# Will this change to a Trainium2 kernel pass its check?

The kernel runs 3 model parts in a row (fastc, vitl, phimoe) on the 8 cores of one Trainium2 chip. It is written with Tile and Bass and kept as a source tree under src/, which a build step joins into one file. The check builds it, runs it in the instruction-level simulator with the race detector on, and compares the outputs with a reference. The source before the change passes.

## The change

~~~diff
--- a/src/common/memory.py
+++ b/src/common/memory.py
@@ -20,7 +20,6 @@
     "fc_n_mv": (18112, "start", "out"),
     "fc_n_rstd": (18144, "start", "out"),
     "fc_n_xn0": (18176, "start", "out"),
-    "fc_n_aside": (32736, "start", "out"),
     "fc_n_xn1": (19200, "start", "out"),
     "fc_mask": (32704, "start", "conv"),
     "fc_xin0": (32768, "start", "ffn1"),
@@ -70,7 +69,6 @@
     "vl_qT": (43008, "ffn2", "vattend"),
     "vl_kT": (47104, "ffn2", "vattend"),
     "vl_cols": (209152, "ffn2", "project"),
-    "fc_cscratch": (3072, "ffn2", "out"),
     "vl_gain": (209920, "ffn2", "ffn2"),
     "vl_bv2": (210240, "ffn2", "enter"),
     "fc_cT0": (16064, "out", "enter"),
@@ -99,7 +97,7 @@
     "vl_n_stats": (37888, "project", "project"),
     "vl_n_mv": (27648, "project", "project"),
     "vl_n_rstd": (27680, "project", "project"),
-    "vl_n_aside": (27712, "project", "project"),
+    "vl_shift": (27712, "project", "project"),
     "vl_n_xn0": (38016, "project", "project"),
     "vl_hT": (40096, "project", "pattend"),
     "ph_last_send": (59392, "project", "mlp"),
--- a/src/common/norms.py
+++ b/src/common/norms.py
@@ -8,56 +8,30 @@
         self.mv = at(name + "_mv", [128, groups, 2], F32)
         self.rstd = at(name + "_rstd", [128, groups], F32)
         self.xn = [at(f"{name}_xn{g}", [128, width], BF16) for g in range(groups)]
-        self.aside = at(name + "_aside", [128, 4], F32)
     def clear(self, m):
-        m.pool.did(m.nc.gpsimd.memset(self.aside[:, :], 1.0))
         return m.pool.did(m.nc.gpsimd.memset(self.mv[:, :, :], 1.0))
     def part(self, m, g, c, x, ready):
         m.dve.wait(ready)
         self.last = m.dve.did(m.nc.vector.bn_stats(out=self.stats[self.p, g, c, :], in_=x))
-    def measure(self, m, g, eps, for_act=False):
+    def measure(self, m, g, eps):
         nc, dve, pool, p = m.nc, m.dve, m.pool, self.p
         dve.wait(self.last)
-        mean = dve.did(nc.vector.bn_aggr(out=self.mv[p, g, :], in_=self.stats[p, g, :, :]))
-        dve.wait(mean)
-        ready = dve.did(nc.vector.tensor_scalar(self.mv[p, g, 1:2], self.mv[p, g, 1:2], eps, None, ALU.add))
-        if for_act:
-            pool.wait(mean)
-            pool.did(nc.gpsimd.tensor_scalar(self.aside[:, 0:1], self.mv[:, g, 0:1], -1.0, None, ALU.mult))
-        pool.wait(ready)
-        t = pool.did(nc.gpsimd.tensor_tensor(self.rstd[:, g : g + 1], self.mv[:, g, 1:2], m.const.half[:, 0:1], ALU.pow))
-        if for_act:
-            pool.wait(t)
-            t = pool.did(nc.gpsimd.tensor_tensor(self.aside[:, 1:2], self.aside[:, 0:1], self.rstd[:, g : g + 1], ALU.mult))
-        return t
-    def apply_by_act(self, m, g, x, root):
-        m.act.wait(root)
-        p = self.p
-        return m.act.did(m.nc.scalar.activation(out=self.xn[g][p, :], in_=x, func=ACT.Identity, scale=self.rstd[p, g : g + 1], bias=self.aside[p, 1:2]))
-    def norm_by_act(self, m, g, x, eps, ready, scratch):
-        nc, act, pool, p, s = m.nc, m.act, m.pool, self.p, self.aside
-        n = self.width
-        act.wait(ready)
-        act.wait(act.did(nc.scalar.activation(out=scratch, in_=x, func=ACT.Identity, accum_out=s[p, 2:3])))
-        act.wait(act.did(nc.scalar.mul(s[p, 0:1], s[p, 2:3], -1.0 / n)))
-        pool.wait(act.did(nc.scalar.activation(out=scratch, in_=x, func=ACT.Square, bias=s[p, 0:1], accum_out=s[p, 3:4])))
-        pool.wait(pool.did(nc.gpsimd.tensor_scalar(self.mv[:, g, 1:2], s[:, 3:4], 1.0 / n, eps, ALU.mult, ALU.add)))
-        pool.wait(pool.did(nc.gpsimd.tensor_tensor(self.rstd[:, g : g + 1], self.mv[:, g, 1:2], m.const.half[:, 0:1], ALU.pow)))
-        return self.apply_by_act(m, g, x, pool.did(nc.gpsimd.tensor_tensor(s[:, 1:2], s[:, 0:1], self.rstd[:, g : g + 1], ALU.mult)))
+        dve.wait(dve.did(nc.vector.bn_aggr(out=self.mv[p, g, :], in_=self.stats[p, g, :, :])))
+        pool.wait(dve.did(nc.vector.tensor_scalar(self.mv[p, g, 1:2], self.mv[p, g, 1:2], eps, None, ALU.add)))
+        return pool.did(nc.gpsimd.tensor_tensor(self.rstd[:, g : g + 1], self.mv[:, g, 1:2], m.const.half[:, 0:1], ALU.pow))
     def rows_of(self, g):
         return self.mv[self.p, g, 0:1], self.rstd[self.p, g : g + 1]
     def apply(self, m, g, x, eps, root=None):
         m.dve.wait(root or self.measure(m, g, eps))
         return m.dve.did(m.nc.vector.tensor_scalar(self.xn[g][self.p, :], x, *self.rows_of(g), ALU.subtract, ALU.mult))
-    def by_both(self, m, x, eps):
-        (mean, root), p = self.rows_of(0), self.p
-        ready = self.measure(m, 0, eps, for_act=True)
-        m.dve.wait(ready)
-        m.act.wait(ready)
+    def by_both(self, m, x, eps, shift):
+        mean, root = self.rows_of(0)
+        m.dve.wait(self.measure(m, 0, eps))
+        m.act.wait(m.dve.did(m.nc.vector.scalar_tensor_tensor(shift[self.p, :], mean, -1.0, root, ALU.mult, ALU.mult)))
         for ps, cols in x[1:]:
-            second = m.dve.did(m.nc.vector.tensor_scalar(self.xn[0][p, cols], ps, mean, root, ALU.subtract, ALU.mult))
+            second = m.dve.did(m.nc.vector.tensor_scalar(self.xn[0][self.p, cols], ps, mean, root, ALU.subtract, ALU.mult))
         ps, cols = x[0]
-        first = m.act.did(m.nc.scalar.activation(out=self.xn[0][p, cols], in_=ps, func=ACT.Identity, scale=root, bias=self.aside[p, 1:2]))
+        first = m.act.did(m.nc.scalar.activation(out=self.xn[0][self.p, cols], in_=ps, func=ACT.Identity, scale=root, bias=shift[self.p, :]))
         return first, second
     def norm(self, m, g, x, eps, ready):
         self.part(m, g, 0, x, ready)
@@ -65,15 +39,13 @@
     def norm_both(self, m, made, eps):
         x0, t = made[0]()
         self.part(m, 0, 0, x0, t)
-        root = self.measure(m, 0, eps, for_act=True)
+        root = self.measure(m, 0, eps)
         x1, t1 = made[1]()
-        first = self.apply_by_act(m, 0, x0, root)
+        first = self.apply(m, 0, x0, eps, root)
         self.part(m, 1, 0, x1, t1)
         return [first, self.apply(m, 1, x1, eps)]
     def own(self):
         return [self.stats, self.mv, self.rstd]
-    def act_own(self):
-        return [self.rstd, self.aside]
 def in_turn(tiles, alone=False):
     half = tiles // 2
     return list(range(tiles)) if alone else [k for j in range(half) for k in (half + j, j)]
--- a/src/fastc/conv.py
+++ b/src/fastc/conv.py
@@ -92,8 +92,8 @@
         done.at(pe.now(), f.hT)
         stay_warm(m, 4, bank=2)
         done.pe = [f.mix_got, m.const.ident, m.const.pick, f.rows, f.pw1, f.diag, f.pw2, *m.arena.pairs[0:3]]
-        done.act = [f.late.cols, f.x, *s.act_own(), m.arena.pairs[2]]
+        done.act = [f.late.cols]
         done.dve = [f.x, *s.own(), f.late.cols, f.mask, m.arena.pairs[2]]
-        done.pool = [*s.act_own(), s.mv, m.const.half]
+        done.pool = [s.rstd, s.mv, m.const.half]
         done.at(zero, f.u)
 
--- a/src/fastc/ffn.py
+++ b/src/fastc/ffn.py
@@ -6,7 +6,7 @@
 from src.fastc.config import GROUPS, HIDDEN, ROWS
 def add_bias(m, out, rows, r, n):
     return m.nc.tensor.matmul(out, lhsT=rows[:, :], rhs=m.const.ident[:, r : r + 1].to_broadcast([128, n]), start=False, stop=True)
-def up_tiles(m, f, up, tag, hT, banks):
+def up_tiles(m, f, up, tag, hT, banks, among):
     nc, pe, act, ticks = m.nc, m.pe, m.act, []
     for t in range(16):
         b, w, c = banks.take(), up[t * len(up) // 16], (t // 4 * 512 + t % 4) % (HIDDEN // len(up))
@@ -17,8 +17,10 @@
         act.wait(pe.did(last))
         ticks.append(act.did(nc.scalar.activation(out=f.hid[:, :, t, :], in_=ps, func=ACT.Silu, bias=f.b_up(tag, t))))
         banks.give(b, ticks[t])
+        if t == 7:
+            among()
     return ticks
-def ffn(m, f, x, tag, up, down, meanwhile, tail, warm, now=(0, 1)):
+def ffn(m, f, x, tag, up, down, meanwhile, tail, warm):
     nc, pe, act, s = m.nc, m.pe, m.act, f.norm
     rows, columns = 16 // len(down), f.early if tag == "f1" else f.late
     row, at = f.row("b_" + tag + "down")
@@ -32,35 +34,37 @@
             keep_warm(m, 3 if g else warm, 3)
             hT.append(turner.scaled(f.hT[:, g, :, :], 4, lambda k: f.cols("g_" + tag, k), lambda k: f.cols("b_" + tag, k), alone=g == 0))
         meanwhile.emit()
-        hid = up_tiles(m, f, up, tag, hT, Banks(m, (0, 1, 2, 3)))
+        hid = up_tiles(m, f, up, tag, hT, Banks(m, (0, 1, 2, 3)), meanwhile.among)
         meanwhile.later(hid[1])
         done.at(pe.now(), f.hT, m.arena.pairs[0], m.arena.pairs[1])
         done.at(act.now(), m.arena.pairs[0], m.arena.pairs[1])
+        made = []
         for g in range(GROUPS):
             ps = m.arena.bank(4 + g)[0:ROWS, :]
             add_row(m, ps, row, at, ROWS)
             for k in range(16):
                 pe.wait(hid[k])
                 last = nc.tensor.matmul(ps, lhsT=f.hid[:, g, k, :], rhs=down[k // rows][:, k % rows, :], start=False, stop=k == 15)
-            made = pe.did(last)
-            if g in now:
-                join(m, f, done, x, g, made, tail)
-            if g == 0:
-                meanwhile.between()
+            made.append(pe.did(last))
+        joins = [lambda g=g: join(m, f, done, x, g, made[g]) for g in range(GROUPS)]
+        tail(done, joins, meanwhile.between)
         meanwhile.end()
         done.pe += [*up, *down, f.rows, m.const.ident, m.const.pick, f.hid, m.arena.pairs[2]]
         done.act += [columns.cols, f.hid, f.b_ups]
         done.dve += [f.x, *s.own(), columns.cols]
         done.pool += [s.rstd, s.mv, m.const.half]
         meanwhile.last(done)
-def join(m, f, done, x, g, made, tail):
+def join(m, f, done, x, g, made):
     m.dve.wait(made)
     old, home = (x[g][:, :], x[g]) if isinstance(x, list) else (x[:, g, :], x)
     t = m.dve.did(m.nc.vector.scalar_tensor_tensor(f.x[:, g, :], m.arena.bank(4 + g)[0:ROWS, :], 0.5, old, ALU.mult, ALU.add))
     done.at(t, m.arena.pairs[2], home)
-    tail(done, g, t)
+    return t
 def then_norm(m, f, eps):
-    def tail(done, g, tick):
-        done.at(f.norm.norm(m, g, f.x[:, g, :], eps, tick), f.norm.xn[g])
+    def tail(done, joins, between):
+        for g in range(GROUPS):
+            done.at(f.norm.norm(m, g, f.x[:, g, :], eps, joins[g]()), f.norm.xn[g])
+            if g == 0:
+                between()
     return tail
 
--- a/src/fastc/final.py
+++ b/src/fastc/final.py
@@ -3,22 +3,21 @@
 from src.common.names import ALU
 from src.common.warm import keep_warm
 from src.fastc.config import EPS, HALO, ROWS
-from src.fastc.ffn import join
 from src.vitl.config import EPS as NEXT_EPS
+def out(m, f, g, tick):
+    nc, dve = m.nc, m.dve
+    f.norm.part(m, g, 0, f.x[:, g, :], tick)
+    dve.wait(f.norm.measure(m, g, EPS))
+    mean, root = f.norm.rows_of(g)
+    dve.wait(dve.did(nc.vector.scalar_tensor_tensor(f.x[:, g, :], f.x[:, g, :], mean, f.bc["g_out"][:, :], ALU.subtract, ALU.mult)))
+    made = dve.did(nc.vector.scalar_tensor_tensor(f.y0[g][:, :], f.x[:, g, :], root, f.bc["b_out"][:, :], ALU.mult, ALU.add))
+    f.norm.part(m, g, 0, f.y0[g][:, :], made)
+    return f.norm.measure(m, g, NEXT_EPS)
 def then_out(m, f):
-    nc, dve = m.nc, m.dve
-    def tail(done, g, tick):
-        f.norm.part(m, g, 0, f.x[:, g, :], tick)
-        dve.wait(f.norm.measure(m, g, EPS))
-        mean, root = f.norm.rows_of(g)
-        dve.wait(dve.did(nc.vector.scalar_tensor_tensor(f.x[:, g, :], f.x[:, g, :], mean, f.bc["g_out"][:, :], ALU.subtract, ALU.mult)))
-        made = dve.did(nc.vector.scalar_tensor_tensor(f.y0[g][:, :], f.x[:, g, :], root, f.bc["b_out"][:, :], ALU.mult, ALU.add))
-        done.at(made, f.y0[g], *f.bc.values())
-        if g == 0:
-            t = f.norm.norm_by_act(m, g, f.y0[g][:, :], NEXT_EPS, made, f.cscratch[:, :])
-            done.at(t, f.norm.xn[g], f.y0[g], f.cscratch, *f.norm.act_own())
-        else:
-            done.at(f.norm.norm(m, g, f.y0[g][:, :], NEXT_EPS, made), f.norm.xn[g], f.y0[g])
+    def tail(done, joins, between):
+        root = out(m, f, 0, joins[0]())
+        joins[1]()
+        done.at(f.norm.apply(m, 0, f.y0[0][:, :], NEXT_EPS, root), f.norm.xn[0], f.y0[0], *f.bc.values())
     return tail
 def turn_out(m, f, g):
     with section(m, "turn_out") as done:
@@ -33,8 +32,9 @@
         done.act = [f.cT[g], m.arena.pairs[3]]
 def second_group(m, f):
     with section(m, "second_group") as done:
-        join(m, f, done, f.x, 1, None, then_out(m, f))
-        done.dve = [f.x, *f.norm.own()]
+        root = out(m, f, 1, None)
+        done.at(f.norm.apply(m, 1, f.y0[1][:, :], NEXT_EPS, root), f.norm.xn[1], f.y0[1])
+        done.dve = [f.x, *f.bc.values(), *f.norm.own()]
         done.pool = [f.norm.rstd, f.norm.mv, m.const.half]
 def to_next(f, v, g):
     return to_all(v.c_all[g][:, :, :, :].rearrange("p r k t -> p r (k t)"), f.cT[g][:, :, :].rearrange("p k t -> p (k t)"), "R p f -> S p R f")
--- a/src/fastc/start.py
+++ b/src/fastc/start.py
@@ -58,7 +58,7 @@
             done.at(pool.did(nc.gpsimd.memset(x[:, :], 0.0)), x)
         m.const.make_rest(m, done)
         done.at(pool.did(nc.gpsimd.memset(f.mix_got[:, :, :], 0.0)), f.mix_got)
-        done.at(cleared, f.norm.mv, f.norm.aside)
+        done.at(cleared, f.norm.mv)
     with section(m, "first_norm") as done:
         act.did(nc.scalar.activation(out=f.rinv[:, 0:1], in_=m.const.half[0:ROWS, 0:1], func=ACT.Silu))
         keep_warm(m, 6)
@@ -67,9 +67,9 @@
         keep_warm(m, 3)
         pe.did(nc.tensor.matmul(m.arena.bank(0)[:, 0:128], lhsT=m.const.ident[:, :], rhs=m.const.ident[:, :], start=True, stop=True))
         done.pe = [m.const.ident, m.const.pick, m.arena.pairs[0]]
-        done.act = [m.const.half, f.rinv, f.xin[0], *f.norm.act_own()]
+        done.act = [m.const.half, f.rinv]
         done.dve = [*f.xin, *f.norm.own()]
-        done.pool = [m.const.half, f.norm.mv, *f.norm.act_own()]
+        done.pool = [m.const.half, f.norm.mv, f.norm.rstd]
 class Meanwhile:
     def __init__(self, m, f):
         self.m, self.f = m, f
@@ -87,8 +87,15 @@
             dve.did(nc.vector.tensor_copy(out=f.rot[a : a + 32, a + 32 : a + 64], in_=m.const.ident[a : a + 32, a : a + 32]))
             dve.did(nc.vector.tensor_copy(out=f.rot[a + 32 : a + 64, a : a + 32], in_=m.const.minus[a + 32 : a + 64, a + 32 : a + 64]))
         self.made = dve.now()
+    def among(self):
+        m, f = self.m, self.f
+        self.taps = f.taps.turn(m, 4, (("taps", 0, 36, 0.5),))
+        m.dve.wait(self.taps)
+        diagonals(m, f, 0, 2)
+        self.made = m.dve.now()
     def later(self, tick):
         m, f, nc, act = self.m, self.f, self.m.nc, self.m.act
+        m.pe.wait(self.taps)
         for j in range(2):
             for g in range(2):
                 self.trig = act.did(nc.scalar.copy(out=f.trig[:, j, g, :, :], in_=f.angles[:, j, g, :].unsqueeze(1).to_broadcast([80, 4, 32])))
@@ -110,17 +117,16 @@
         act.did(nc.scalar.copy(out=f.trigT[:, :, :].rearrange("p j t -> p (j t)"), in_=m.arena.bank16(1)[:, 0 : 2 * OWN]))
     def last(self, done):
         f, m = self.f, self.m
-        done.pe += [f.early.rows, f.up_rows, f.late.rows, f.trig]
+        done.pe += [f.early.rows, f.up_rows, f.taps.rows, f.late.rows, f.trig]
         done.at(self.wqk, f.wqk, f.wq, f.wk)
         done.act += [f.early.cols, m.arena.pairs[2], f.trig, f.angles, f.late.cols, f.trigT, m.arena.pairs[0]]
-        done.at(self.made, m.const.ident, m.const.minus, f.rot, f.qT, f.kT, f.V)
-def diagonals(m, f):
-    nc, dve = m.nc, m.dve
+        done.at(self.made, f.diag, f.taps.cols, m.const.ident, m.const.minus, f.rot, f.qT, f.kT, f.V)
+def diagonals(m, f, first, n):
+    for k in range(first, first + n):
+        for j in range(TAPS):
+            m.dve.did(m.nc.vector.tensor_scalar(f.diag[:, k, j, :], m.const.ident[:, :], f.taps("taps", 4 * j + k), None, ALU.mult))
+def other_diagonals(m, f):
     with section(m, "diagonals") as done:
-        dve.wait(f.taps.turn(m, 4, (("taps", 0, 36, 0.5),)))
-        for k in range(4):
-            for j in range(TAPS):
-                dve.did(nc.vector.tensor_scalar(f.diag[:, k, j, :], m.const.ident[:, :], f.taps("taps", 4 * j + k), None, ALU.mult))
-        done.pe = [f.taps.rows, m.const.ident, m.arena.pairs[2]]
-        done.dve = [f.diag, f.taps.cols, m.const.ident, m.arena.pairs[2]]
+        diagonals(m, f, 2, 2)
+        done.dve = [f.diag, f.taps.cols, m.const.ident]
 
--- a/src/fastc/state.py
+++ b/src/fastc/state.py
@@ -44,7 +44,6 @@
         self.gate = at("fc_gate", [128, 4, WINDOW], F32)
         self.u = at("fc_u", [128, 4, 224], BF16)
         self.y0 = [at(f"fc_y0{j}", [ROWS, 512], BF16) for j in range(2)]
-        self.cscratch = at("fc_cscratch", [ROWS, 512], BF16)
         self.cT = [at(f"fc_cT{j}", [128, 4, 80], BF16) for j in range(2)]
         add = stream.add
         self.f1up = [add(f"f1up{j}", 0, 8192 * j, v("w_f1up")[:, 1024 * j : 1024 * j + 1024]) for j in range(2)]
--- a/src/schedule.py
+++ b/src/schedule.py
@@ -7,7 +7,7 @@
 from src.fastc.ffn import ffn, then_norm
 from src.fastc.final import second_group, then_out, to_next, to_rows, turn_out
 from src.fastc.qkv import queries_keys, to_heads, values, values_to_heads
-from src.fastc.start import Meanwhile, diagonals, load_small, start
+from src.fastc.start import Meanwhile, load_small, other_diagonals, start
 from src.fastc.state import Fastc
 from src.phimoe import attend as ph_attend
 from src.phimoe.leave import leave, mix_to_all, y2_of_all
@@ -31,7 +31,7 @@
     with opened(m, [f.V[:, :, 0:64]], 3, "values") as cc:
         values(m, f)
         cc.send(*values_to_heads(f))
-    diagonals(m, f)
+    other_diagonals(m, f)
     stream.start(4, 5, 6, 7, behind=(f.kT, f.V))
     with opened(m, [f.mix_got[0:84, :, :]], 1) as cc:
         fc_attend.attend(m, f)
@@ -41,7 +41,7 @@
     with opened(m, [c[:, :, :, :] for c in v.c_all], 2) as cc:
         conv(m, f)
         stream.start(10, 11)
-        ffn(m, f, f.x, "f2", f.f2up, f.f2down, Fold(m, v), then_out(m, f), 5, now=(0,))
+        ffn(m, f, f.x, "f2", f.f2up, f.f2down, Fold(m, v), then_out(m, f), 5)
         turn_out(m, f, 0)
         cc.send(to_next(f, v, 0))
         second_group(m, f)
--- a/src/vitl/fold.py
+++ b/src/vitl/fold.py
@@ -19,6 +19,8 @@
         dve.wait(zero)
         dve.did(nc.vector.memset(v.kT[64:65, :, :], 1.0))
         dve.did(nc.vector.memset(v.V[:, :, :, 64:65], 1.0))
+    def among(self):
+        pass
     def between(self):
         pass
     def end(self):
--- a/src/vitl/project.py
+++ b/src/vitl/project.py
@@ -36,12 +36,12 @@
         turner = Turner(m, done, v.mixT, 128)
         x = add_mix(m, v, turner)
         done.at(pe.now(), v.mix_got, v.b_o, v.xr, v.mixT, v.wo, *m.arena.pairs[1:3])
-        ready = s.by_both(m, x, EPS)
+        ready = s.by_both(m, x, EPS, v.shift)
         keep_warm(m, 9)
         turner.home = v.hT
         turner.flip(lambda k: s.xn[0][:, 128 * k : 128 * k + 128], 8, ready)
         done.at(pe.now(), s.xn[0])
-        done.at(act.now(), s.xn[0], *s.act_own(), m.arena.pairs[2])
+        done.at(act.now(), s.xn[0], v.shift, *s.own(), m.arena.pairs[2])
         ticks = turner.scaled(v.hT, 8, lambda k: v.cols("g_m", k), lambda k: v.cols("b_m", k))
         dve.wait(ticks[3], ticks[7])
         sent = dve.did(nc.vector.tensor_copy(out=h.last_send[:, :, :], in_=v.hT[:, :, LAST : LAST + ROWS]))
@@ -50,8 +50,8 @@
             dve.did(nc.vector.tensor_tensor(v.xb[:, cols], ps, v.b_down[:, cols], ALU.add))
         done.pe = [m.const.ident, m.const.pick, m.arena.pairs[0]]
         done.act = [v.mixT, v.cols.cols]
-        done.dve = [v.mixT, v.cols.cols, v.xb, v.b_down, *s.own(), *s.xn, *m.arena.pairs[1:3]]
-        done.pool = [*s.act_own(), s.mv, m.const.half]
+        done.dve = [v.mixT, v.cols.cols, v.xb, v.b_down, v.shift, *s.own(), *s.xn, *m.arena.pairs[1:3]]
+        done.pool = [s.rstd, s.mv, m.const.half]
 def last_to_all(m, h, cc):
     cc.from_core(m, 7, h.last_got[:, :, :], h.last_send[:, :, :])
 
--- a/src/vitl/state.py
+++ b/src/vitl/state.py
@@ -29,6 +29,7 @@
         self.b_down = at("vl_b_down", [128, 1024], BF16)
         self.xb = at("vl_xb", [128, 1024], F32)
         self.norm = Norm(m, "vl_n", 128, 1, 1024)
+        self.shift = at("vl_shift", [128, 1], F32)
         self.hT = at("vl_hT", [128, 8, 128], BF16)
         self.hid = [at(f"vl_hid{j}", [128, 8, 128], BF16) for j in range(4)]
         self.y1 = [at(f"vl_y1{i}", [128, width], BF16) for i, (_, width, _) in enumerate(PIECES)]
~~~

## Review

The change moves the tap turn and half of the diagonals into Meanwhile.among, inside the first FFN of src/fastc/ffn.py, adds a PE wait to Meanwhile.later, and drops the Act-side norm. In emit, later, between, end and last of src/fastc/start.py, which engine issues each instruction, and which waits and section claims stand around Meanwhile and diagonals before the change?

~~~text
$ cat -n src/fastc/start.py | sed -n '70,130p'
70	        done.act = [m.const.half, f.rinv, f.xin[0], *f.norm.act_own()]
71	        done.dve = [*f.xin, *f.norm.own()]
72	        done.pool = [m.const.half, f.norm.mv, *f.norm.act_own()]
73	class Meanwhile:
74	    def __init__(self, m, f):
75	        self.m, self.f = m, f
76	    def before(self):
77	        m, f = self.m, self.f
78	        m.act.wait(f.early.turn(m, 5, line=m.act))
79	    def emit(self):
80	        m, f, nc, dve = self.m, self.f, self.m.nc, self.m.dve
81	        m.act.wait(f.turn_up_bias(m, 5))
82	        zero = [dve.did(nc.vector.memset(t, 0.0)) for t in (f.rot[:, :], f.qT[:, :], f.kT[:, :])][-1]
83	        dve.wait(zero)
84	        dve.did(nc.vector.memset(f.kT[64:65, :], 1.0))
85	        dve.did(nc.vector.memset(f.V[:, :, 64:65], 1.0))
86	        for a in (0, 64):
87	            dve.did(nc.vector.tensor_copy(out=f.rot[a : a + 32, a + 32 : a + 64], in_=m.const.ident[a : a + 32, a : a + 32]))
88	            dve.did(nc.vector.tensor_copy(out=f.rot[a + 32 : a + 64, a : a + 32], in_=m.const.minus[a + 32 : a + 64, a + 32 : a + 64]))
89	        self.made = dve.now()
90	    def later(self, tick):
91	        m, f, nc, act = self.m, self.f, self.m.nc, self.m.act
92	        for j in range(2):
93	            for g in range(2):
94	                self.trig = act.did(nc.scalar.copy(out=f.trig[:, j, g, :, :], in_=f.angles[:, j, g, :].unsqueeze(1).to_broadcast([80, 4, 32])))
95	    def between(self):
96	        m, f = self.m, self.f
97	        for c, w in enumerate((f.wq, f.wk)):
98	            self.wqk = m.dve.did(m.nc.vector.tensor_copy(out=f.wqk[:, :, :, c, :], in_=w[:, :, :].rearrange("p k (h c) -> p k h c", c=64)))
99	    def end(self):
100	        m, f, nc, pe, act = self.m, self.f, self.m.nc, self.m.pe, self.m.act
101	        act.wait(f.late.turn(m, 0, line=act))
102	        c = f.late.at["b_pw1"] + 4
103	        act.did(nc.scalar.mul(f.late.cols[:, c : c + 4], f.late.cols[:, c : c + 4], 0.5))
104	        pe.wait(self.trig)
105	        for j in range(2):
106	            ps = m.arena.bank16(1)[:, j * OWN : (j + 1) * OWN]
107	            for g in range(2):
108	                last = nc.tensor.transpose(ps[:, g * 80 : g * 80 + 80], f.trig[:, j, g, :, :].rearrange("p c n -> p (c n)"), m.const.ident[0:80, 0:80])
109	        act.wait(pe.did(last))
110	        act.did(nc.scalar.copy(out=f.trigT[:, :, :].rearrange("p j t -> p (j t)"), in_=m.arena.bank16(1)[:, 0 : 2 * OWN]))
111	    def last(self, done):
112	        f, m = self.f, self.m
113	        done.pe += [f.early.rows, f.up_rows, f.late.rows, f.trig]
114	        done.at(self.wqk, f.wqk, f.wq, f.wk)
115	        done.act += [f.early.cols, m.arena.pairs[2], f.trig, f.angles, f.late.cols, f.trigT, m.arena.pairs[0]]
116	        done.at(self.made, m.const.ident, m.const.minus, f.rot, f.qT, f.kT, f.V)
117	def diagonals(m, f):
118	    nc, dve = m.nc, m.dve
119	    with section(m, "diagonals") as done:
120	        dve.wait(f.taps.turn(m, 4, (("taps", 0, 36, 0.5),)))
121	        for k in range(4):
122	            for j in range(TAPS):
123	                dve.did(nc.vector.tensor_scalar(f.diag[:, k, j, :], m.const.ident[:, :], f.taps("taps", 4 * j + k), None, ALU.mult))
124	        done.pe = [f.taps.rows, m.const.ident, m.arena.pairs[2]]
125	        done.dve = [f.diag, f.taps.cols, m.const.ident, m.arena.pairs[2]]
~~~

Those lines show emit, later, between and end with taps turned in bank 4 in a section of its own, after the first FFN; m.arena.pairs[2] is claimed there. Where does src/common/memory.py place fc_diag and the tap tiles?

~~~text
$ cat -n src/common/memory.py | sed -n '1,80p'
1	STAGES = ("start", "ffn1", "heads", "attend", "conv", "ffn2", "out",
2	          "enter", "vattend", "keys", "project", "mlp",
3	          "pattend", "leave")
4	SLAB = 212_000
5	RING_AT, SLOT, RING = 61_440, 16_384, 8
6	FIXED_AT = RING_AT + RING * SLOT
7	PLAN = {
8	    "ident": (0, "start", "leave"),
9	    "minus": (256, "start", "keys"),
10	    "pick": (512, "start", "project"),
11	    "half": (1856, "start", "pattend"),
12	    "fc_early_rows": (2048, "start", "ffn1"),
13	    "fc_up_rows": (6144, "start", "ffn1"),
14	    "fc_taps_rows": (3072, "start", "heads"),
15	    "fc_rows": (2432, "start", "heads"),
16	    "fc_bias_rows": (4096, "start", "ffn2"),
17	    "fc_angles": (9216, "start", "ffn1"),
18	    "fc_mix_got": (16000, "start", "conv"),
19	    "fc_n_stats": (18048, "start", "out"),
20	    "fc_n_mv": (18112, "start", "out"),
21	    "fc_n_rstd": (18144, "start", "out"),
22	    "fc_n_xn0": (18176, "start", "out"),
23	    "fc_n_aside": (32736, "start", "out"),
24	    "fc_n_xn1": (19200, "start", "out"),
25	    "fc_mask": (32704, "start", "conv"),
26	    "fc_xin0": (32768, "start", "ffn1"),
27	    "fc_xin1": (33792, "start", "ffn1"),
28	    "fc_rinv": (60896, "start", "attend"),
29	    "tops": (210976, "start", "vattend"),
30	    "fc_early_cols": (2304, "ffn1", "ffn1"),
31	    "fc_b_ups": (2880, "ffn1", "ffn2"),
32	    "fc_cols": (2688, "ffn1", "ffn2"),
33	    "fc_taps_cols": (3328, "ffn1", "heads"),
34	    "fc_trig": (8192, "ffn1", "ffn1"),
35	    "fc_x": (9856, "ffn1", "out"),
36	    "fc_hT": (20224, "ffn1", "ffn2"),
37	    "fc_diag": (21568, "ffn1", "conv"),
38	    "fc_trigT": (30784, "ffn1", "heads"),
39	    "fc_rot": (31424, "ffn1", "heads"),
40	    "fc_hid": (34816, "ffn1", "ffn1", "ffn2", "ffn2"),
41	    "fc_wqk": (40960, "ffn1", "heads"),
42	    "fc_qT": (53760, "ffn1", "attend"),
43	    "fc_kT": (56352, "ffn1", "attend"),
44	    "fc_V": (58912, "ffn1", "attend"),
45	    "fc_raw": (32768, "heads", "heads"),
46	    "fc_straight": (35328, "heads", "heads"),
47	    "fc_turned": (36608, "heads", "heads"),
48	    "fc_qk": (49152, "heads", "attend"),
49	    "fc_v0": (51712, "heads", "attend"),
50	    "fc_v1": (52736, "heads", "attend"),
51	    "fc_mix_send": (13952, "attend", "conv"),
52	    "fc_PT0": (32768, "attend", "attend"),
53	    "fc_PT1": (36224, "attend", "attend"),
54	    "fc_rest": (60256, "attend", "attend"),
55	    "fc_part": (60768, "attend", "attend"),
56	    "fc_bc_g_out": (6144, "conv", "out"),
57	    "fc_bc_b_out": (7168, "conv", "out"),
58	    "fc_gate": (32768, "conv", "conv"),
59	    "fc_u": (35456, "conv", "conv"),
60	    "vl_c_all0": (51200, "conv", "enter"),
61	    "vl_c_all1": (56320, "conv", "enter"),
62	    "vl_rows": (208896, "conv", "ffn2"),
63	    "vl_bv": (209984, "conv", "out"),
64	    "vl_gb16": (209408, "conv", "out"),
65	    "ph_rows": (210496, "conv", "keys"),
66	    "ph_flag": (209440, "conv", "mlp"),
67	    "vl_V": (13952, "ffn2", "vattend"),
68	    "vl_b_o": (25600, "ffn2", "project"),
69	    "fc_y00": (40960, "ffn2", "vattend"),
70	    "vl_qT": (43008, "ffn2", "vattend"),
71	    "vl_kT": (47104, "ffn2", "vattend"),
72	    "vl_cols": (209152, "ffn2", "project"),
73	    "fc_cscratch": (3072, "ffn2", "out"),
74	    "vl_gain": (209920, "ffn2", "ffn2"),
75	    "vl_bv2": (210240, "ffn2", "enter"),
76	    "fc_cT0": (16064, "out", "enter"),
77	    "fc_cT1": (16704, "out", "enter"),
78	    "fc_y01": (41984, "out", "vattend"),
79	    "vl_bias": (209952, "out", "enter"),
80	    "vl_c": (2048, "enter", "enter"),
~~~

start.py line 120 gives the tap turn in bank 4 before the change. In src/fastc/ffn.py, which banks and waits do up_tiles, ffn, join and then_norm use before the change?

~~~text
$ cat -n src/fastc/ffn.py | sed -n '1,70p'
1	from src.common.consts import add_row
2	from src.common.engines import Banks, section
3	from src.common.names import ACT, ALU
4	from src.common.norms import Turner, in_turn
5	from src.common.warm import keep_warm
6	from src.fastc.config import GROUPS, HIDDEN, ROWS
7	def add_bias(m, out, rows, r, n):
8	    return m.nc.tensor.matmul(out, lhsT=rows[:, :], rhs=m.const.ident[:, r : r + 1].to_broadcast([128, n]), start=False, stop=True)
9	def up_tiles(m, f, up, tag, hT, banks):
10	    nc, pe, act, ticks = m.nc, m.pe, m.act, []
11	    for t in range(16):
12	        b, w, c = banks.take(), up[t * len(up) // 16], (t // 4 * 512 + t % 4) % (HIDDEN // len(up))
13	        ps = m.arena.bank(b)[:, 0 : GROUPS * ROWS].rearrange("p (g t) -> p g t", g=GROUPS)
14	        for i, k in enumerate(in_turn(4)):
15	            pe.wait(hT[0][k], hT[1][k])
16	            last = nc.tensor.matmul(ps, lhsT=w[:, k, c : c + 509 : 4], rhs=f.hT[:, :, k, :], start=i == 0, stop=i == 3)
17	        act.wait(pe.did(last))
18	        ticks.append(act.did(nc.scalar.activation(out=f.hid[:, :, t, :], in_=ps, func=ACT.Silu, bias=f.b_up(tag, t))))
19	        banks.give(b, ticks[t])
20	    return ticks
21	def ffn(m, f, x, tag, up, down, meanwhile, tail, warm, now=(0, 1)):
22	    nc, pe, act, s = m.nc, m.pe, m.act, f.norm
23	    rows, columns = 16 // len(down), f.early if tag == "f1" else f.late
24	    row, at = f.row("b_" + tag + "down")
25	    with section(m, "ffn_" + tag) as done:
26	        turner, hT = Turner(m, done, f.hT, ROWS), []
27	        for g in range(GROUPS):
28	            turner.flip(lambda k: s.xn[g][:, 128 * k : 128 * k + 128], 4)
29	            done.at(pe.now(), s.xn[g])
30	            if g == 0:
31	                meanwhile.before()
32	            keep_warm(m, 3 if g else warm, 3)
33	            hT.append(turner.scaled(f.hT[:, g, :, :], 4, lambda k: f.cols("g_" + tag, k), lambda k: f.cols("b_" + tag, k), alone=g == 0))
34	        meanwhile.emit()
35	        hid = up_tiles(m, f, up, tag, hT, Banks(m, (0, 1, 2, 3)))
36	        meanwhile.later(hid[1])
37	        done.at(pe.now(), f.hT, m.arena.pairs[0], m.arena.pairs[1])
38	        done.at(act.now(), m.arena.pairs[0], m.arena.pairs[1])
39	        for g in range(GROUPS):
40	            ps = m.arena.bank(4 + g)[0:ROWS, :]
41	            add_row(m, ps, row, at, ROWS)
42	            for k in range(16):
43	                pe.wait(hid[k])
44	                last = nc.tensor.matmul(ps, lhsT=f.hid[:, g, k, :], rhs=down[k // rows][:, k % rows, :], start=False, stop=k == 15)
45	            made = pe.did(last)
46	            if g in now:
47	                join(m, f, done, x, g, made, tail)
48	            if g == 0:
49	                meanwhile.between()
50	        meanwhile.end()
51	        done.pe += [*up, *down, f.rows, m.const.ident, m.const.pick, f.hid, m.arena.pairs[2]]
52	        done.act += [columns.cols, f.hid, f.b_ups]
53	        done.dve += [f.x, *s.own(), columns.cols]
54	        done.pool += [s.rstd, s.mv, m.const.half]
55	        meanwhile.last(done)
56	def join(m, f, done, x, g, made, tail):
57	    m.dve.wait(made)
58	    old, home = (x[g][:, :], x[g]) if isinstance(x, list) else (x[:, g, :], x)
59	    t = m.dve.did(m.nc.vector.scalar_tensor_tensor(f.x[:, g, :], m.arena.bank(4 + g)[0:ROWS, :], 0.5, old, ALU.mult, ALU.add))
60	    done.at(t, m.arena.pairs[2], home)
61	    tail(done, g, t)
62	def then_norm(m, f, eps):
63	    def tail(done, g, tick):
64	        done.at(f.norm.norm(m, g, f.x[:, g, :], eps, tick), f.norm.xn[g])
65	    return tail
~~~

start.py line 120 also shows that diagonals waits on f.taps.turn through the DVE. In src/common/norms.py, which engine does each step of the norm before the change and what does it wait for?

~~~text
$ cat -n src/common/norms.py | sed -n '1,80p'
1	from src.common.names import ACT, ALU, BF16, F32
2	class Norm:
3	    def __init__(self, m, name, rows, groups, width, first=0):
4	        self.rows, self.groups, self.width, self.p = rows, groups, width, slice(first, first + rows)
5	        self.parts = 1 if width <= 512 else 3
6	        at = m.arena.at
7	        self.stats = at(name + "_stats", [128, groups, self.parts, 6], F32)
8	        self.mv = at(name + "_mv", [128, groups, 2], F32)
9	        self.rstd = at(name + "_rstd", [128, groups], F32)
10	        self.xn = [at(f"{name}_xn{g}", [128, width], BF16) for g in range(groups)]
11	        self.aside = at(name + "_aside", [128, 4], F32)
12	    def clear(self, m):
13	        m.pool.did(m.nc.gpsimd.memset(self.aside[:, :], 1.0))
14	        return m.pool.did(m.nc.gpsimd.memset(self.mv[:, :, :], 1.0))
15	    def part(self, m, g, c, x, ready):
16	        m.dve.wait(ready)
17	        self.last = m.dve.did(m.nc.vector.bn_stats(out=self.stats[self.p, g, c, :], in_=x))
18	    def measure(self, m, g, eps, for_act=False):
19	        nc, dve, pool, p = m.nc, m.dve, m.pool, self.p
20	        dve.wait(self.last)
21	        mean = dve.did(nc.vector.bn_aggr(out=self.mv[p, g, :], in_=self.stats[p, g, :, :]))
22	        dve.wait(mean)
23	        ready = dve.did(nc.vector.tensor_scalar(self.mv[p, g, 1:2], self.mv[p, g, 1:2], eps, None, ALU.add))
24	        if for_act:
25	            pool.wait(mean)
26	            pool.did(nc.gpsimd.tensor_scalar(self.aside[:, 0:1], self.mv[:, g, 0:1], -1.0, None, ALU.mult))
27	        pool.wait(ready)
28	        t = pool.did(nc.gpsimd.tensor_tensor(self.rstd[:, g : g + 1], self.mv[:, g, 1:2], m.const.half[:, 0:1], ALU.pow))
29	        if for_act:
30	            pool.wait(t)
31	            t = pool.did(nc.gpsimd.tensor_tensor(self.aside[:, 1:2], self.aside[:, 0:1], self.rstd[:, g : g + 1], ALU.mult))
32	        return t
33	    def apply_by_act(self, m, g, x, root):
34	        m.act.wait(root)
35	        p = self.p
36	        return m.act.did(m.nc.scalar.activation(out=self.xn[g][p, :], in_=x, func=ACT.Identity, scale=self.rstd[p, g : g + 1], bias=self.aside[p, 1:2]))
37	    def norm_by_act(self, m, g, x, eps, ready, scratch):
38	        nc, act, pool, p, s = m.nc, m.act, m.pool, self.p, self.aside
39	        n = self.width
40	        act.wait(ready)
41	        act.wait(act.did(nc.scalar.activation(out=scratch, in_=x, func=ACT.Identity, accum_out=s[p, 2:3])))
42	        act.wait(act.did(nc.scalar.mul(s[p, 0:1], s[p, 2:3], -1.0 / n)))
43	        pool.wait(act.did(nc.scalar.activation(out=scratch, in_=x, func=ACT.Square, bias=s[p, 0:1], accum_out=s[p, 3:4])))
44	        pool.wait(pool.did(nc.gpsimd.tensor_scalar(self.mv[:, g, 1:2], s[:, 3:4], 1.0 / n, eps, ALU.mult, ALU.add)))
45	        pool.wait(pool.did(nc.gpsimd.tensor_tensor(self.rstd[:, g : g + 1], self.mv[:, g, 1:2], m.const.half[:, 0:1], ALU.pow)))
46	        return self.apply_by_act(m, g, x, pool.did(nc.gpsimd.tensor_tensor(s[:, 1:2], s[:, 0:1], self.rstd[:, g : g + 1], ALU.mult)))
47	    def rows_of(self, g):
48	        return self.mv[self.p, g, 0:1], self.rstd[self.p, g : g + 1]
49	    def apply(self, m, g, x, eps, root=None):
50	        m.dve.wait(root or self.measure(m, g, eps))
51	        return m.dve.did(m.nc.vector.tensor_scalar(self.xn[g][self.p, :], x, *self.rows_of(g), ALU.subtract, ALU.mult))
52	    def by_both(self, m, x, eps):
53	        (mean, root), p = self.rows_of(0), self.p
54	        ready = self.measure(m, 0, eps, for_act=True)
55	        m.dve.wait(ready)
56	        m.act.wait(ready)
57	        for ps, cols in x[1:]:
58	            second = m.dve.did(m.nc.vector.tensor_scalar(self.xn[0][p, cols], ps, mean, root, ALU.subtract, ALU.mult))
59	        ps, cols = x[0]
60	        first = m.act.did(m.nc.scalar.activation(out=self.xn[0][p, cols], in_=ps, func=ACT.Identity, scale=root, bias=self.aside[p, 1:2]))
61	        return first, second
62	    def norm(self, m, g, x, eps, ready):
63	        self.part(m, g, 0, x, ready)
64	        return self.apply(m, g, x, eps)
65	    def norm_both(self, m, made, eps):
66	        x0, t = made[0]()
67	        self.part(m, 0, 0, x0, t)
68	        root = self.measure(m, 0, eps, for_act=True)
69	        x1, t1 = made[1]()
70	        first = self.apply_by_act(m, 0, x0, root)
71	        self.part(m, 1, 0, x1, t1)
72	        return [first, self.apply(m, 1, x1, eps)]
73	    def own(self):
74	        return [self.stats, self.mv, self.rstd]
75	    def act_own(self):
76	        return [self.rstd, self.aside]
77	def in_turn(tiles, alone=False):
78	    half = tiles // 2
79	    return list(range(tiles)) if alone else [k for j in range(half) for k in (half + j, j)]
80	class Turner:
~~~

norms.py lines 33 to 46 show Act norms waiting for Pool ticks, and memory.py shows fc_diag placed from ffn1 to conv. In src/common/engines.py, what do did, wait, now, Done.at and section count and release?

~~~text
$ cat -n src/common/engines.py | sed -n '1,60p'
1	from contextlib import contextmanager
2	class Line:
3	    def __init__(self, sem, engine):
4	        self.engine, self.sem, self.n, self.seen = engine, sem, 0, {}
5	    def did(self, ins):
6	        ins.then_inc(self.sem, 1)
7	        self.n += 1
8	        return self, self.n
9	    def wait(self, *ticks):
10	        for tick in ticks:
11	            if tick is None:
12	                continue
13	            line, n = tick
14	            if self.seen.get(line, 0) < n:
15	                self.engine.wait_ge(line.sem, n)
16	                self.seen[line] = n
17	    def now(self):
18	        return self, self.n
19	class Done:
20	    def __init__(self):
21	        self.pe, self.act, self.dve, self.pool, self.more = [], [], [], [], {}
22	    def at(self, tick, *tensors):
23	        line, n = tick
24	        self.more.setdefault((line.sem, n), []).extend(tensors)
25	@contextmanager
26	def section(m, name):
27	    lines = {"pe": m.pe, "act": m.act, "dve": m.dve, "pool": m.pool}
28	    for line in lines.values():
29	        line.n, line.seen = 0, {}
30	    done, table = Done(), {}
31	    with m.tc.tile_critical(name=name, done=table):
32	        yield done
33	        for key, line in lines.items():
34	            tensors = getattr(done, key)
35	            assert line.n > 0 or not tensors, (name, key)
36	            if line.n:
37	                table.setdefault((line.sem, line.n), []).extend(whole(t) for t in tensors)
38	        for key, tensors in done.more.items():
39	            table.setdefault(key, []).extend(whole(t) for t in tensors)
40	def whole(t):
41	    return t[(slice(None),) * len(t.shape)]
42	class Banks:
43	    def __init__(self, m, banks):
44	        self.m, self.banks, self.turn, self.free = m, banks, 0, {}
45	    def take(self):
46	        b = self.banks[self.turn % len(self.banks)]
47	        self.turn += 1
48	        self.m.pe.wait(self.free.get(b))
49	        return b
50	    def give(self, b, tick):
51	        self.free[b] = tick
~~~

The listing of norms.py stopped at line 80. How does Turner in src/common/norms.py choose its bank, and which waits guard the bank between flip and scaled?

~~~text
$ cat -n src/common/norms.py | sed -n '77,130p'
77	def in_turn(tiles, alone=False):
78	    half = tiles // 2
79	    return list(range(tiles)) if alone else [k for j in range(half) for k in (half + j, j)]
80	class Turner:
81	    def __init__(self, m, done, home, rows, p=None):
82	        self.m, self.done, self.home, self.rows, self.p, self.free = m, done, home, rows, p or slice(0, 128), {}
83	        self.pitch = self.p.stop - self.p.start
84	    def flip(self, src, tiles, xn=None, first=6):
85	        m, half, ticks = self.m, tiles // 2, []
86	        for i in range(2):
87	            m.pe.wait(*(xn if xn and isinstance(xn[0], tuple) else (xn,)), self.free.get(first + i))
88	            for j in range(half):
89	                to = m.arena.bank16(first + i)[:, j * self.pitch : (j + 1) * self.pitch]
90	                t = m.nc.tensor.transpose(to, src(i * half + j), m.const.ident[self.p, self.p])
91	            ticks.append(m.pe.did(t))
92	        self.flipped = first, ticks
93	        self.done.at(ticks[1], m.arena.pairs[first // 2])
94	        return self.flipped
95	    def _bank(self, b, half):
96	        return self.m.arena.bank16(b)[:, 0 : half * self.pitch].rearrange("p (k t) -> p k t", t=self.pitch)
97	    def _read(self, b, tick):
98	        self.free[b] = tick
99	        self.done.at(tick, self.m.arena.pairs[b // 2], self.home)
100	    def plain(self, out, tiles, of=None):
101	        m, half, ticks, (first, flipped) = self.m, tiles // 2, [], of or self.flipped
102	        for i, line in enumerate((m.act, m.dve)):
103	            line.wait(flipped[i])
104	            src, dst = self._bank(first + i, half)[:, :, 0 : self.rows], out[:, i * half : (i + 1) * half, :]
105	            t = line.did(m.nc.scalar.copy(out=dst, in_=src) if i == 0 else m.nc.vector.tensor_copy(out=dst, in_=src))
106	            self._read(first + i, t)
107	            ticks += [t] * half
108	        return ticks
109	    def scaled(self, out, tiles, gain, bias, func=ACT.Identity, alone=False):
110	        m, half, ticks, (first, flipped) = self.m, tiles // 2, [], self.flipped
111	        for i in range(2):
112	            by_act = i == 0 or alone or func != ACT.Identity
113	            line = m.act if by_act else m.dve
114	            line.wait(flipped[i])
115	            for j in range(half):
116	                k, src = i * half + j, self._bank(first + i, half)[:, j, 0 : self.rows]
117	                if by_act:
118	                    t = m.nc.scalar.activation(out=out[:, k, :], in_=src, func=func, scale=gain(k), bias=bias(k))
119	                else:
120	                    t = m.nc.vector.tensor_scalar(out[:, k, :], src, gain(k), bias(k), ALU.mult, ALU.add)
121	                ticks.append(line.did(t))
122	            self._read(first + i, ticks[-1])
123	        return ticks
~~~

start.py lines 78, 81, 101 and 120 call turn and turn_up_bias with a bank number, and no definition was printed. Where over the whole of src/ are turn, taps, diag and aside named?

~~~text
$ grep -rnE 'def turn|taps|\.diag|aside|act_own|cscratch|by_act|norm_both|by_both|diagonals|class .*(Rows|Cols|Columns)' src
src/vitl/project.py:8:def turn_bias(m, v):
src/vitl/project.py:39:        ready = s.by_both(m, x, EPS)
src/vitl/project.py:44:        done.at(act.now(), s.xn[0], *s.act_own(), m.arena.pairs[2])
src/vitl/project.py:54:        done.pool = [*s.act_own(), s.mv, m.const.half]
src/schedule.py:1:from src.common.exchange import aside, in_written_order, on_core_0, opened
src/schedule.py:10:from src.fastc.start import Meanwhile, diagonals, load_small, start
src/schedule.py:34:    diagonals(m, f)
src/schedule.py:56:    aside(m, (), *to_rows(f, y0_all))
src/schedule.py:85:    with opened(m, [y1[0][0]], 1, "aside") as cc:
src/common/columns.py:2:class Columns:
src/common/columns.py:19:    def turn(self, m, bank, scaled=(), line=None):
src/common/memory.py:14:    "fc_taps_rows": (3072, "start", "heads"),
src/common/memory.py:23:    "fc_n_aside": (32736, "start", "out"),
src/common/memory.py:33:    "fc_taps_cols": (3328, "ffn1", "heads"),
src/common/memory.py:73:    "fc_cscratch": (3072, "ffn2", "out"),
src/common/memory.py:102:    "vl_n_aside": (27712, "project", "project"),
src/common/exchange.py:46:def aside(m, behind, *moves):
src/common/exchange.py:47:    with opened(m, [out for out, *_ in moves], len(moves), "aside") as cc:
src/common/norms.py:11:        self.aside = at(name + "_aside", [128, 4], F32)
src/common/norms.py:13:        m.pool.did(m.nc.gpsimd.memset(self.aside[:, :], 1.0))
src/common/norms.py:26:            pool.did(nc.gpsimd.tensor_scalar(self.aside[:, 0:1], self.mv[:, g, 0:1], -1.0, None, ALU.mult))
src/common/norms.py:31:            t = pool.did(nc.gpsimd.tensor_tensor(self.aside[:, 1:2], self.aside[:, 0:1], self.rstd[:, g : g + 1], ALU.mult))
src/common/norms.py:33:    def apply_by_act(self, m, g, x, root):
src/common/norms.py:36:        return m.act.did(m.nc.scalar.activation(out=self.xn[g][p, :], in_=x, func=ACT.Identity, scale=self.rstd[p, g : g + 1], bias=self.aside[p, 1:2]))
src/common/norms.py:37:    def norm_by_act(self, m, g, x, eps, ready, scratch):
src/common/norms.py:38:        nc, act, pool, p, s = m.nc, m.act, m.pool, self.p, self.aside
src/common/norms.py:46:        return self.apply_by_act(m, g, x, pool.did(nc.gpsimd.tensor_tensor(s[:, 1:2], s[:, 0:1], self.rstd[:, g : g + 1], ALU.mult)))
src/common/norms.py:52:    def by_both(self, m, x, eps):
src/common/norms.py:60:        first = m.act.did(m.nc.scalar.activation(out=self.xn[0][p, cols], in_=ps, func=ACT.Identity, scale=root, bias=self.aside[p, 1:2]))
src/common/norms.py:65:    def norm_both(self, m, made, eps):
src/common/norms.py:70:        first = self.apply_by_act(m, 0, x0, root)
src/common/norms.py:75:    def act_own(self):
src/common/norms.py:76:        return [self.rstd, self.aside]
src/common/norms.py:112:            by_act = i == 0 or alone or func != ACT.Identity
src/common/norms.py:113:            line = m.act if by_act else m.dve
src/common/norms.py:117:                if by_act:
src/phimoe/rows.py:33:    diag = dve.did(nc.vector.tensor_scalar(h.diag[:, :], h.ident32[0:OWN, 0:OWN], h.root[0:OWN, 1:2], None, ALU.mult))
src/phimoe/rows.py:38:    dve.wait(pe.did(nc.tensor.matmul(roots, lhsT=h.ones[:, :], rhs=h.diag[:, :], start=True, stop=True)))
src/phimoe/state.py:29:        self.diag = at("ph_diag", [OWN, OWN], F32)
src/phimoe/prepare.py:24:def turn_keys(m, h):
(69 lines in all)
~~~

engines.py line 29 resets every count per section and section fills one table; schedule.py line 34 ran diagonals after values. The hazards: bank 4, fc_diag and taps claims, conv claims on Act, joins order. Which engine and waits does turn in columns.py use?

~~~text
$ cat -n src/common/columns.py | sed -n '1,50p'
1	from src.common.names import BF16, F32
2	class Columns:
3	    def __init__(self, m, name, vectors, spare=0):
4	        self.at, rows = {}, 0
5	        for key, v in vectors:
6	            self.at[key] = rows
7	            rows += v.shape[0] // 128
8	        rows += spare
9	        assert rows <= 128
10	        self.name, self.vectors, self.n = name, vectors, rows
11	        self.rows = m.arena.at(name + "_rows", [128, 128], BF16)
12	        self.cols = m.arena.at(name + "_cols", [128, rows], F32)
13	    def load(self, m, done, queue, more=()):
14	        moves = [(self.rows[self.at[k] : self.at[k] + v.shape[0] // 128, :], v.rearrange("(k p) -> k p", p=128)) for k, v in self.vectors]
15	        sem = m.tc.alloc_semaphore("in_" + self.name)
16	        for out, src in [*moves, *more]:
17	            queue.dma_start(out=out, in_=src).then_inc(sem, 16)
18	        done.more[(sem, 16 * (len(moves) + len(more)))] = [self.rows]
19	    def turn(self, m, bank, scaled=(), line=None):
20	        out = m.arena.bank16(bank)[:, 0 : self.n]
21	        t = m.pe.did(m.nc.tensor.transpose(out, self.rows[0 : self.n, :], m.const.ident[0 : self.n, 0 : self.n]))
22	        if line is m.act:
23	            m.act.wait(t)
24	            return m.act.did(m.nc.scalar.copy(out=self.cols[:, :], in_=out))
25	        m.dve.wait(t)
26	        t = m.dve.did(m.nc.vector.tensor_copy(out=self.cols[:, :], in_=out))
27	        for key, k, n, factor in scaled:
28	            m.dve.wait(t)
29	            c = self.cols[:, self.at[key] + k : self.at[key] + k + n]
30	            t = m.dve.did(m.nc.vector.tensor_scalar(c, c, factor, None, m.alu.mult))
31	        return t
32	    def __call__(self, key, k=0):
33	        c = self.at[key] + k
34	        return self.cols[:, c : c + 1]
~~~

The grep over src/ shows norm_both defined in norms.py line 65, while conv.py takes s.act_own in the diff. In src/fastc/conv.py, which Act instructions touch f.x, the norm tiles or m.arena.pairs[2]?

~~~text
$ cat -n src/fastc/conv.py | sed -n '1,60p'
1	from src.common.consts import add_row
2	from src.common.engines import Banks, section
3	from src.common.names import ACT, ALU
4	from src.common.norms import Turner, in_turn
5	from src.common.warm import keep_warm, stay_warm
6	from src.fastc.config import EPS, GROUPS, HALO, ROWS, TAPS, WINDOW
7	def project(m, f, done, key, w, hT, order, bank):
8	    nc, pe, dve, made = m.nc, m.pe, m.dve, []
9	    for g in range(GROUPS):
10	        add_row(m, m.arena.bank(bank + g)[0:ROWS, :], *f.row(key), ROWS)
11	    for g in range(GROUPS):
12	        ps, ticks = m.arena.bank(bank + g)[0:ROWS, :], hT(g)
13	        for n, k in enumerate(order):
14	            pe.wait(ticks[k])
15	            last = nc.tensor.matmul(ps, lhsT=f.hT[:, g, k, :], rhs=w[:, k, :], start=False, stop=n == 3)
16	        made.append(pe.did(last))
17	    def add(g):
18	        dve.wait(made[g])
19	        t = dve.did(nc.vector.tensor_tensor(f.x[:, g, :], m.arena.bank(bank + g)[0:ROWS, :], f.x[:, g, :], ALU.add))
20	        done.at(t, m.arena.pairs[bank // 2])
21	        return f.x[:, g, :], t
22	    out = f.norm.norm_both(m, [lambda: add(0), lambda: add(1)], EPS)
23	    for g in range(GROUPS if key == "b_pw2" else 0):
24	        done.at(out[g], f.norm.xn[g])
25	    return out
26	def gated(m, f, hT):
27	    nc, pe, act, dve = m.nc, m.pe, m.act, m.dve
28	    gates, values, (rows, at) = Banks(m, (0, 1)), Banks(m, (2, 3)), f.row("b_pw1")
29	    for t in range(4):
30	        b = [gates.take(), values.take()]
31	        ps = [m.arena.bank(i)[:, 0:WINDOW] for i in b]
32	        nc.tensor.matmul(ps[1], lhsT=rows[:, t * 128 : t * 128 + 128], rhs=m.const.pick[:, at, 0:WINDOW], start=True, stop=False)
33	        for j, c in ((0, 512 + t * 128), (1, t * 128)):
34	            out = ps[j].rearrange("p (g t) -> p g t", g=GROUPS)
35	            for n, k in enumerate(in_turn(4)):
36	                pe.wait(hT[0][k], hT[1][k])
37	                last = nc.tensor.matmul(out, lhsT=f.pw1[:, k, c : c + 128], rhs=f.hT[:, :, k, :], start=j == 0 and n == 0, stop=n == 3)
38	            ready = pe.did(last)
39	            if j == 0:
40	                act.wait(ready)
41	                gate = act.did(nc.scalar.activation(out=f.gate[:, t, :], in_=ps[0], func=ACT.Tanh, scale=0.5, bias=f.gate_bias(t)))
42	                gates.give(b[0], gate)
43	        dve.wait(ready, gate)
44	        made = dve.did(nc.vector.scalar_tensor_tensor(f.u[:, t, HALO : HALO + WINDOW], f.gate[:, t, :], 1.0, ps[1], ALU.add, ALU.mult))
45	        values.give(b[1], made)
46	    dve.wait(made)
47	    for side, c in ((0, HALO), (1, WINDOW)):
48	        made = dve.did(nc.vector.tensor_scalar(f.u[:, :, c : c + HALO], f.u[:, :, c : c + HALO], f.mask[:, side : side + 1], None, ALU.mult))
49	    return made
50	def conv(m, f):
51	    nc, pe, act, dve, pool, s = m.nc, m.pe, m.act, m.dve, m.pool, f.norm
52	    xn_block = lambda g: lambda k: s.xn[g][:, 128 * k : 128 * k + 128]
53	    with section(m, "conv") as done:
54	        turner = Turner(m, done, f.hT, ROWS)
55	        for c in (slice(0, HALO), slice(HALO + WINDOW, 224)):
56	            zero = pool.did(nc.gpsimd.memset(f.u[:, :, c], 0.0))
57	        mix_block = lambda g: lambda k: f.mix_got[:, g, 128 * k : 128 * k + 128]
58	        mixT = {}
59	        def turned_mix(g):
60	            if g == 0:
~~~

The first part of conv.py ends at line 60. In lines 58 to 100, which tick and engine write xn, read bank 4 or 5 and carry the claims on f.x and m.arena.pairs[2]?

~~~text
$ cat -n src/fastc/conv.py | sed -n '58,100p'
58	        mixT = {}
59	        def turned_mix(g):
60	            if g == 0:
61	                of = [turner.flip(mix_block(j), 4, first=first) for j, first in enumerate((6, 0))]
62	                mixT.update((j, turner.plain(f.hT[:, j, :, :], 4, of[j])) for j in range(GROUPS))
63	            return mixT[g]
64	        xn = project(m, f, done, "b_o", f.wo, turned_mix, in_turn(4), 4)
65	        done.at(pe.now(), f.wo)
66	        keep_warm(m, 6)
67	        hT = []
68	        for g in range(GROUPS):
69	            turner.flip(xn_block(g), 4, xn[g])
70	            keep_warm(m, 2 if g else 6)
71	            hT.append(turner.scaled(f.hT[:, g, :, :], 4, lambda k: f.cols("g_c", k), lambda k: f.cols("b_c", k), alone=g == 0))
72	        made = gates = gated(m, f, hT)
73	        done.at(act.now(), f.gate, m.arena.pairs[0])
74	        keep_warm(m, 2, 5)
75	        pe.wait(made, zero)
76	        conved = []
77	        for g in range(GROUPS):
78	            for t in range(4):
79	                ps = m.arena.bank(4 + g)[:, t * 128 : t * 128 + 128]
80	                for j in range(TAPS):
81	                    c = g * ROWS + j
82	                    last = nc.tensor.matmul(ps, lhsT=f.u[:, t, c : c + 128], rhs=f.diag[:, t, j, :], start=j == 0, stop=j == TAPS - 1)
83	            conved.append((m.arena.bank(4 + g)[0:ROWS, :], pe.did(last)))
84	        xn = s.norm_both(m, [lambda: conved[0], lambda: conved[1]], EPS)
85	        def turned_dw(g):
86	            turner.flip(xn_block(g), 4, xn[g])
87	            keep_warm(m, 2, 3)
88	            return turner.scaled(f.hT[:, g, :, :], 4, lambda k: f.cols("g_dw", k), lambda k: f.cols("b_dw", k), ACT.Silu)
89	        done.at(pe.now(), f.u)
90	        done.at(gates, f.gate, f.u, m.arena.pairs[1])
91	        project(m, f, done, "b_pw2", f.pw2, turned_dw, range(4), 0)
92	        done.at(pe.now(), f.hT)
93	        stay_warm(m, 4, bank=2)
94	        done.pe = [f.mix_got, m.const.ident, m.const.pick, f.rows, f.pw1, f.diag, f.pw2, *m.arena.pairs[0:3]]
95	        done.act = [f.late.cols, f.x, *s.act_own(), m.arena.pairs[2]]
96	        done.dve = [f.x, *s.own(), f.late.cols, f.mask, m.arena.pairs[2]]
97	        done.pool = [*s.act_own(), s.mv, m.const.half]
98	        done.at(zero, f.u)
~~~

Once norm_both is off Act, conv.py lines 26 to 92 leave Act with Tanh, scaled and plain, whose tiles done.act, the done.at of line 73 and the turner claim. Which banks and engines does src/vitl/fold.py use inside the second FFN?

~~~text
$ cat -n src/vitl/fold.py | sed -n '1,70p'
1	from src.common.engines import section
2	from src.common.names import ALU
3	class Fold:
4	    def __init__(self, m, v):
5	        self.m, self.v = m, v
6	    def before(self):
7	        pass
8	    def emit(self):
9	        m, v, nc, dve = self.m, self.v, self.m.nc, self.m.dve
10	        t = dve.did(nc.vector.tensor_copy(out=v.gain[:, :], in_=v.gb16[:, 0, :]))
11	        three = lambda t: t.rearrange("p (j c) -> p j c", j=3)
12	        for k in range(4):
13	            dve.wait(t)
14	            dve.wait(dve.did(nc.vector.tensor_scalar(three(v.low[:, :]), v.raw[:, k:24:8, :], v.gain[:, k : k + 1], None, ALU.mult)))
15	            t = dve.did(nc.vector.scalar_tensor_tensor(three(v.folded[:, k, :]), v.raw[:, 4 + k : 24 : 8, :], v.gain[:, 4 + k : 5 + k], three(v.low[:, :]), ALU.mult, ALU.add))
16	    def later(self, tick):
17	        v, nc, dve = self.v, self.m.nc, self.m.dve
18	        zero = [dve.did(nc.vector.memset(t, 0.0)) for t in (v.bv2[:, :], v.b_o[:, :], v.qT[:, :, :], v.kT[:, :, :])][-1]
19	        dve.wait(zero)
20	        dve.did(nc.vector.memset(v.kT[64:65, :, :], 1.0))
21	        dve.did(nc.vector.memset(v.V[:, :, :, 64:65], 1.0))
22	    def between(self):
23	        pass
24	    def end(self):
25	        self.v.cols.turn(self.m, 0, line=self.m.act)
26	    def last(self, done):
27	        v = self.v
28	        done.pe += [v.cols.rows]
29	        done.act += [v.cols.cols, self.m.arena.pairs[0]]
30	        done.dve += [v.low, v.raw, v.folded, v.gain, v.gb16, v.qT, v.kT, v.V, v.bv2, v.b_o]
31	def fold_bias_now(m, v):
32	    with section(m, "fold_bias") as done:
33	        fold_bias(m, v)
34	        done.pe = [v.raw, v.gb16, v.bv, m.const.pick, m.arena.pairs[1]]
35	        done.dve = [v.bias, v.bv2, v.cols.cols, m.arena.pairs[1]]
36	def fold_bias(m, v):
37	    nc, pe, dve, c = m.nc, m.pe, m.dve, v.cols
38	    ps = m.arena.bank(2)
39	    for j in range(2):
40	        for k in range(8):
41	            t = nc.tensor.matmul(ps[:, j : j + 1], lhsT=v.raw[:, 8 * j + k, :], rhs=v.gb16[:, 1, k : k + 1], start=k == 0, stop=k == 7)
42	    dve.wait(pe.did(t))
43	    a = c.at["b_q"]
44	    dve.did(nc.vector.tensor_tensor(v.bias[:, :], ps[:, 0:2], c.cols[:, a : a + 2], ALU.add))
45	    ps = m.arena.bank(3)[0:1, 0:128]
46	    for k in range(8):
47	        nc.tensor.matmul(ps, lhsT=v.gb16[:, 1, k : k + 1], rhs=v.raw[:, 16 + k, :], start=k == 0, stop=False)
48	    dve.wait(pe.did(nc.tensor.matmul(ps, lhsT=m.const.pick[0:1, 0, 0:1], rhs=v.bv[:, :], start=False, stop=True)))
49	    dve.did(nc.vector.tensor_copy(out=v.bv2[0:1, :], in_=ps))
~~~

fold.py uses bank 0 for its turn and DVE memsets before the down product. Does any line of src/ outside the diff still name act_own, cscratch, apply_by_act, norm_by_act, the norm's aside or diagonals?

~~~text
$ grep -rnE 'act_own|cscratch|norm_by_act|apply_by_act|self\.aside|norm\.aside|s\.aside|_aside"|\bdiagonals\b|\bby_both|for_act' src
src/vitl/project.py:39:        ready = s.by_both(m, x, EPS)
src/vitl/project.py:44:        done.at(act.now(), s.xn[0], *s.act_own(), m.arena.pairs[2])
src/vitl/project.py:54:        done.pool = [*s.act_own(), s.mv, m.const.half]
src/schedule.py:10:from src.fastc.start import Meanwhile, diagonals, load_small, start
src/schedule.py:34:    diagonals(m, f)
src/common/memory.py:23:    "fc_n_aside": (32736, "start", "out"),
src/common/memory.py:73:    "fc_cscratch": (3072, "ffn2", "out"),
src/common/memory.py:102:    "vl_n_aside": (27712, "project", "project"),
src/common/norms.py:11:        self.aside = at(name + "_aside", [128, 4], F32)
src/common/norms.py:13:        m.pool.did(m.nc.gpsimd.memset(self.aside[:, :], 1.0))
src/common/norms.py:18:    def measure(self, m, g, eps, for_act=False):
src/common/norms.py:24:        if for_act:
src/common/norms.py:26:            pool.did(nc.gpsimd.tensor_scalar(self.aside[:, 0:1], self.mv[:, g, 0:1], -1.0, None, ALU.mult))
src/common/norms.py:29:        if for_act:
src/common/norms.py:31:            t = pool.did(nc.gpsimd.tensor_tensor(self.aside[:, 1:2], self.aside[:, 0:1], self.rstd[:, g : g + 1], ALU.mult))
src/common/norms.py:33:    def apply_by_act(self, m, g, x, root):
src/common/norms.py:36:        return m.act.did(m.nc.scalar.activation(out=self.xn[g][p, :], in_=x, func=ACT.Identity, scale=self.rstd[p, g : g + 1], bias=self.aside[p, 1:2]))
src/common/norms.py:37:    def norm_by_act(self, m, g, x, eps, ready, scratch):
src/common/norms.py:38:        nc, act, pool, p, s = m.nc, m.act, m.pool, self.p, self.aside
src/common/norms.py:46:        return self.apply_by_act(m, g, x, pool.did(nc.gpsimd.tensor_tensor(s[:, 1:2], s[:, 0:1], self.rstd[:, g : g + 1], ALU.mult)))
src/common/norms.py:52:    def by_both(self, m, x, eps):
src/common/norms.py:54:        ready = self.measure(m, 0, eps, for_act=True)
src/common/norms.py:60:        first = m.act.did(m.nc.scalar.activation(out=self.xn[0][p, cols], in_=ps, func=ACT.Identity, scale=root, bias=self.aside[p, 1:2]))
src/common/norms.py:68:        root = self.measure(m, 0, eps, for_act=True)
src/common/norms.py:70:        first = self.apply_by_act(m, 0, x0, root)
src/common/norms.py:75:    def act_own(self):
src/common/norms.py:76:        return [self.rstd, self.aside]
src/fastc/start.py:61:        done.at(cleared, f.norm.mv, f.norm.aside)
src/fastc/start.py:70:        done.act = [m.const.half, f.rinv, f.xin[0], *f.norm.act_own()]
src/fastc/start.py:72:        done.pool = [m.const.half, f.norm.mv, *f.norm.act_own()]
src/fastc/start.py:117:def diagonals(m, f):
src/fastc/start.py:119:    with section(m, "diagonals") as done:
src/fastc/final.py:18:            t = f.norm.norm_by_act(m, g, f.y0[g][:, :], NEXT_EPS, made, f.cscratch[:, :])
src/fastc/final.py:19:            done.at(t, f.norm.xn[g], f.y0[g], f.cscratch, *f.norm.act_own())
src/fastc/state.py:47:        self.cscratch = at("fc_cscratch", [ROWS, 512], BF16)
src/fastc/conv.py:95:        done.act = [f.late.cols, f.x, *s.act_own(), m.arena.pairs[2]]
src/fastc/conv.py:97:        done.pool = [*s.act_own(), s.mv, m.const.half]
~~~

The last grep printed the complete list over src/: each use of act_own, cscratch, both act norms and the norm's aside lies on a line that the diff rewrites or removes. Open questions left: transitivity of waits in the race detector, taken as likely. Does the changed kernel pass its check?

## Verdict

1. The tap turn and diagonals 0 and 1 move into ffn_f1; Act norms become DVE norms; the second join of ffn_f2 moves out of second_group.
2. Bank 4: columns.py lines 21 to 30 have DVE wait for the PE transpose. The new m.pe.wait(self.taps) in later precedes add_row into bank 4 (ffn.py lines 40 and 41). Closed.
3. Memory: fc_diag and fc_taps_cols already start at ffn1 (memory.py lines 33 and 37); vl_shift takes the bytes of vl_n_aside. Closed.
4. Claims: made covers diag and taps.cols, PE covers taps.rows. In conv, Act keeps Tanh, scaled and plain, so f.x and pairs[2] may leave done.act. Closed.
5. Same-engine order: in out, DVE waits for the Pool root that the first measure returns, and part waits for made; conv's second norm (line 84) follows the PE ticks of line 83, and PE had waited for the first norm's xn at line 69; the wait of line 86 is for the second norm's own xn. Closed.
6. by_both: DVE waits for rstd from Pool, Act waits for DVE's shift; rstd reaches Act through DVE, likely accepted as ordered.
7. Cycles: DVE waits for PE at t == 7, PE for that DVE tick after the up tiles; joins wait only for earlier PE ticks. Fold.end uses bank 0, so bank 5 is intact. Closed.
8. Values: shift is minus mean times rstd; the apply at group 0 repeats group 1's formula. The heaviest risk, bank 4, comes out safe: passes.

Forecast: passes.

## The check

~~~text
tile_stack_fastc_vitl_phimoe.py: 39 modules, 1947 lines
Relative error of output 0 in the simulator: 3.701e-03
Relative error of output 1 in the simulator: 4.550e-03
Relative error of output 2 in the simulator: 5.666e-03
1 passed
~~~

## What the pass rests on

The check passed with output errors of 3.701e-03, 4.550e-03 and 5.666e-03, so the verdict agreed. Bank 4 weighed most. Which lines of src/fastc now name self.taps or bank 4, and is the PE wait in later alone on its line?

~~~text
$ grep -rnE 'self\.taps|among|bank\(4|turn\(m, [0-9]' src/fastc
src/fastc/start.py:78:        m.act.wait(f.early.turn(m, 5, line=m.act))
src/fastc/start.py:90:    def among(self):
src/fastc/start.py:92:        self.taps = f.taps.turn(m, 4, (("taps", 0, 36, 0.5),))
src/fastc/start.py:93:        m.dve.wait(self.taps)
src/fastc/start.py:98:        m.pe.wait(self.taps)
src/fastc/start.py:108:        act.wait(f.late.turn(m, 0, line=act))
src/fastc/state.py:14:        self.taps = Columns(m, "fc_taps", [("taps", v("taps").rearrange("j f -> (j f)"))])
src/fastc/conv.py:79:                ps = m.arena.bank(4 + g)[:, t * 128 : t * 128 + 128]
src/fastc/conv.py:83:            conved.append((m.arena.bank(4 + g)[0:ROWS, :], pe.did(last)))
src/fastc/ffn.py:9:def up_tiles(m, f, up, tag, hT, banks, among):
src/fastc/ffn.py:21:            among()
src/fastc/ffn.py:37:        hid = up_tiles(m, f, up, tag, hT, Banks(m, (0, 1, 2, 3)), meanwhile.among)
src/fastc/ffn.py:43:            ps = m.arena.bank(4 + g)[0:ROWS, :]
src/fastc/ffn.py:60:    t = m.dve.did(m.nc.vector.scalar_tensor_tensor(f.x[:, g, :], m.arena.bank(4 + g)[0:ROWS, :], 0.5, old, ALU.mult, ALU.add))
src/fastc/qkv.py:58:            ps = m.arena.bank(4 + g)[0:HALF, :]
~~~

The grep in src/fastc shows that the wait stands alone. The race detector's view of PSUM has not been read. Which lines of lib/concourse name RaceCondition, and do they cover PSUM?

~~~text
$ grep -rnE 'RaceCondition|race_detect|detect_race' lib/concourse
(library or docs, not printed)
~~~

race_detector.pyi lines 41 to 44 place PsumBankConflict among the RaceCondition classes, so PSUM is likely covered, and start.py line 98 holds the PE wait. What stands directly around lines 90 to 98 in the changed file?

~~~text
$ cat -n src/fastc/start.py | sed -n '86,106p'
86	        for a in (0, 64):
87	            dve.did(nc.vector.tensor_copy(out=f.rot[a : a + 32, a + 32 : a + 64], in_=m.const.ident[a : a + 32, a : a + 32]))
88	            dve.did(nc.vector.tensor_copy(out=f.rot[a + 32 : a + 64, a : a + 32], in_=m.const.minus[a + 32 : a + 64, a + 32 : a + 64]))
89	        self.made = dve.now()
90	    def among(self):
91	        m, f = self.m, self.f
92	        self.taps = f.taps.turn(m, 4, (("taps", 0, 36, 0.5),))
93	        m.dve.wait(self.taps)
94	        diagonals(m, f, 0, 2)
95	        self.made = m.dve.now()
96	    def later(self, tick):
97	        m, f, nc, act = self.m, self.f, self.m.nc, self.m.act
98	        m.pe.wait(self.taps)
99	        for j in range(2):
100	            for g in range(2):
101	                self.trig = act.did(nc.scalar.copy(out=f.trig[:, j, g, :, :], in_=f.angles[:, j, g, :].unsqueeze(1).to_broadcast([80, 4, 32])))
102	    def between(self):
103	        m, f = self.m, self.f
104	        for c, w in enumerate((f.wq, f.wk)):
105	            self.wqk = m.dve.did(m.nc.vector.tensor_copy(out=f.wqk[:, :, :, c, :], in_=w[:, :, :].rearrange("p k (h c) -> p k h c", c=64)))
106	    def end(self):
~~~

The grep pointed to race_detector.pyi lines 41 to 54 for the race classes. How does that file describe PsumBankConflict and plain memory races, so that the failure without the PE wait can be named?

~~~text
$ cat -n lib/concourse/race_detector.pyi | sed -n '30,80p'
(library or docs, not printed)
~~~

start.py line 98 is a line of its own, and race_detector.pyi says that unordered accesses by two engines to the same quadrant of 32 partitions of a PSUM bank are a PsumBankConflict, a kind of RaceCondition. Does the kernel without that PE wait stop with a race on bank 4?

In start.py line 98, m.pe.wait(self.taps) holds PE until the DVE has copied the turned taps out of bank 4. The add_row of group 0 (ffn.py) then overwrites bank 4. The PE waits in up_tiles, for hT and for Act ticks of the Silu tiles in Banks.take, do not follow that copy. Without line 98 nothing read orders the DVE read before the PE write, so the race detector should stop the run in ffn_f1 on banks45.

~~~diff
--- a/src/fastc/start.py
+++ b/src/fastc/start.py
@@ -95,7 +95,6 @@
         self.made = m.dve.now()
     def later(self, tick):
         m, f, nc, act = self.m, self.f, self.m.nc, self.m.act
-        m.pe.wait(self.taps)
         for j in range(2):
             for g in range(2):
                 self.trig = act.did(nc.scalar.copy(out=f.trig[:, j, g, :, :], in_=f.angles[:, j, g, :].unsqueeze(1).to_broadcast([80, 4, 32])))
~~~

Data race: the race detector should raise RaceCondition or its subclass PsumBankConflict in the simulator, naming the PSUM tensor banks45, between the DVE copy of the taps and the PE add_row of group 0 in ffn_f1.

~~~text
tile_stack_fastc_vitl_phimoe.py: 39 modules, 1946 lines
E   concourse.bass_interp.WorkerRaceCondition: Worker process crashed during simulation: 1 (exit code 1), 2 (exit code 1), 3 (exit code 1), 4 (exit code 1), 5 (exit code 1), 6 (exit code 1), 7 (exit code 1), 8 (exit code 1)
E   Worker 1 raised bass_rust.PsumBankConflict: PSUM bank conflict (core 0): PE WRITE(banks45) and the earlier DVE READ(banks45) both use PSUM bank 4, partitions 0-31, and nothing orders them: the earlier instruction is DVE instruction #23 and engine PE is only synchronized with DVE instructions through #13. Two engines may not access one 2048-byte PSUM bank within the same 32-partition quadrant at the same time, reads included and whether or not their bytes overlap (here partitions 0-127 on DVE and 0-83 on PE): the bank is one single-ported RAM per partition and the hardware does not arbitrate. On trn2 the NEFF runs to completion and NRT reports TRAINIUM_NC_ERROR_TYPE_PSUM_COLLISION (NRT_EXEC_COMPLETED_WITH_ERR, code 1004), a colliding read can return corrupted data and a colliding Activation or DVE write is mostly dropped; measured for every pairing of a PE write, an Activation read or write and a DVE read or write in one block, clean across quadrants and across banks. Order the two with a semaphore wait, or put them on different banks. (neuron-cc's scheduler fences such pairs, in 
E   Prior Instruction I-514 : DVE TensorCopy wait:S[did_pe]>=16 out=[dt.float32@timed_kernel/fc_taps_cols_108_set:[[36, 128], [1, 36]]] in=[dt.bfloat16@banks45_set:[[2048, 128], [1, 36]]]  update:S[did_dve]++1 layer=timed_kernel
E   Current Instruction I-596 :  PE Matmult wait:S[in_rows]>=96 out=[dt.float32@banks45_set:[[1024, 84], [1, 512]]] in=[dt.bfloat16@timed_kernel/fc_bias_rows_109_set:[[1024, 128], [1, 512]], dt.bfloat16@timed_kernel/pick_96_set:[[672, 128], [1, 84]]] start_tensor_calc=True stop_tensor_calc=False tile_size=(128, 128) tile_position=(0, 0)  layer=timed_kernel
E   Prior READ AP: PhysicalAccessPattern(ap=[[2048, 128], [1, 36]], offset=0, dtype=dt.bfloat16, dynamic_ap_info=None, memref='banks45', memsetref='banks45_set', shape_register=None, bass_ap=None)
E   Current WRITE AP: PhysicalAccessPattern(ap=[[1024, 84], [1, 512]], offset=0, dtype=dt.float32, dynamic_ap_info=None, memref='banks45', memsetref='banks45_set', shape_register=None, bass_ap=None)
E   Prior Instruction Traceback:
E     File "test_sim_stack_fastc_vitl_phimoe.py", line 1161, in test_tile_stack_fastc_vitl_phimoe
E       _rtest()
E     File "test_sim_stack_fastc_vitl_phimoe.py", line 867, in test_tile_stack_fastc_vitl_phimoe
E       _ret = tile_stack_fastc_vitl_phimoe_kernel(tc, ins, outs)
E     File "src/main.py:12, in tile_stack_fastc_vitl_phimoe_kernel
E       schedule__run(common_machine__Machine(tc, ins, outs))
E     File "src/schedule.py:104, in schedule__run
E       schedule__fastc(m, f, v, h, stream)
E     File "src/schedule.py:27, in schedule__fastc
E       fastc_ffn__ffn(m, f, f.xin, "f1", f.f1up, f.f1down, fastc_start__Meanwhile(m, f), fastc_ffn__then_norm(m, f, fastc_config__EPS), 3)
E     File "src/fastc/ffn.py:37, in fastc_ffn__ffn
E       hid = fastc_ffn__up_tiles(m, f, up, tag, hT, common_engines__Banks(m, (0, 1, 2, 3)), meanwhile.among)
E     File "src/fastc/ffn.py:21, in fastc_ffn__up_tiles
E       among()
E     File "src/fastc/start.py:92, in among
E       self.taps = f.taps.turn(m, 4, (("taps", 0, 36, 0.5),))
E     File "src/common/columns.py:26, in turn
E       t = m.dve.did(m.nc.vector.tensor_copy(out=self.cols[:, :], in_=out))
E   Current Instruction Traceback:
E     File "test_sim_stack_fastc_vitl_phimoe.py", line 1161, in test_tile_stack_fastc_vitl_phimoe
E       _rtest()
E     File "test_sim_stack_fastc_vitl_phimoe.py", line 867, in test_tile_stack_fastc_vitl_phimoe
E       _ret = tile_stack_fastc_vitl_phimoe_kernel(tc, ins, outs)
E     File "src/main.py:12, in tile_stack_fastc_vitl_phimoe_kernel
E       schedule__run(common_machine__Machine(tc, ins, outs))
E     File "src/schedule.py:104, in schedule__run
E       schedule__fastc(m, f, v, h, stream)
E     File "src/schedule.py:27, in schedule__fastc
E       fastc_ffn__ffn(m, f, f.xin, "f1", f.f1up, f.f1down, fastc_start__Meanwhile(m, f), fastc_ffn__then_norm(m, f, fastc_config__EPS), 3)
E     File "src/fastc/ffn.py:44, in fastc_ffn__ffn
E       common_consts__add_row(m, ps, row, at, fastc_config__ROWS)
E     File "src/common/consts.py:26, in common_consts__add_row
E       return m.nc.tensor.matmul(out, lhsT=m.const.pick[:, j, 0:n], rhs=rows, start=first, stop=last)
E   (The other workers' errors are in this exception's `raised`, and on stderr.)
1 failed
~~~

## Why

The change moves the tap turn into the section ffn_f1: PE transposes f.taps.rows into bank 4 and DVE copies the result to fc_taps_cols; later add_row for group 0 has PE write bank 4. In src/fastc/start.py, m.pe.wait(self.taps) makes PE wait on did_dve for the scaling after that copy. With this line the check passed. With it removed, worker 1 raised PsumBankConflict on banks45: the PE write met DVE read #23, while PE was synchronized with DVE through #13 only. The runs do not isolate the moved join, the split diagonals, the DVE norms or vl_shift. In these versions, bank 4 held with the tap turn in a section of its own before the change and with PE waiting for DVE in ffn_f1 after it, and failed with that wait removed.

Read before the verdict: src/fastc/start.py:70-130, src/common/memory.py:1-80, src/fastc/ffn.py:1-70, src/common/norms.py:1-80, src/common/engines.py:1-60, src/common/norms.py:77-130, src/common/columns.py:1-50, src/fastc/conv.py:1-60, src/fastc/conv.py:58-100, src/vitl/fold.py:1-70.
